# Will this change to a Trainium2 kernel pass its check?

The kernel runs 3 model parts in a row (unet, mamba780, pythia1b) on the 8 cores of one Trainium2 chip. It is written with Tile and Bass and kept as a source tree under src/, which a build step joins into one file. The check builds it, runs it in the instruction-level simulator with the race detector on, and compares the outputs with a reference. The source before the change passes.

## The change

~~~diff
--- a/src/common/consts.py
+++ b/src/common/consts.py
@@ -30,6 +30,7 @@
     g.affine_select(out=by_group, in_=by_group, compare_op=OP.not_equal, fill=1.0, base=0, pattern=[[0, 4], [-1, 4], [0, 8]], channel_multiplier=1)
     g.memset(s.identf[:], 0.0)
     diagonal(nc, s.identf[:], 128, 1.0)
+    g.memset(s.ones[:], 1.0)
     g.memset(s.mhalf[:], -0.5)
     g.memset(s.epsc[:, 0:1], 0.0)
     g.memset(s.epsc[:, 1:2], 1e-6)
@@ -49,7 +50,6 @@
 def third(k):
     nc, s = k.nc, k.s
     g = nc.gpsimd
-    g.memset(s.ones[:], 1.0)
     g.memset(s.onesf[:], 1.0)
     g.memset(s.negmask[:], 0.0)
     g.affine_select(out=s.negmask[:], in_=s.negmask[:], compare_op=OP.is_ge, fill=NEG, base=0, pattern=[[1, 128]], channel_multiplier=-1)
--- a/src/common/exchange.py
+++ b/src/common/exchange.py
@@ -1,6 +1,6 @@
 from contextlib import contextmanager
 from src.common.types import GROUP
-LOCAL = 2
+LOCAL = 3
 @contextmanager
 def opened(k, outs, pieces):
     with k.tc.collective(replica_groups=GROUP, shared_outs=outs, sems=pieces + LOCAL) as cc:
--- a/src/common/stream.py
+++ b/src/common/stream.py
@@ -6,11 +6,17 @@
         for dst, src in parts:
             k.nc.sync.dma_start(out=dst, in_=src).then_inc(k.ring[slot], 16)
         done[(k.ring[slot], 16 * len(parts))] = [tensor[:]]
-def now(k, name, loads, queue=None):
-    done, q = {}, queue or k.nc.sync
+def now(k, name, loads):
+    done = {}
     with k.tc.tile_critical(name=name, done=done):
-        for slot, tensor, parts in loads:
+        issue(k, done, loads)
+def start(k, x, vectors, weights):
+    done = {}
+    with k.tc.tile_critical(name="first_loads", done=done):
+        issue(k, done, x)
+        for slot, tensor, parts in vectors:
             for dst, src in parts:
-                q.dma_start(out=dst, in_=src).then_inc(k.ring[slot], 16)
+                k.nc.scalar.dma_start(out=dst, in_=src).then_inc(k.ring[slot], 16)
             done[(k.ring[slot], 16 * len(parts))] = [tensor[:]]
+        issue(k, done, weights, [(k.ring[slot], 16 * len(parts))])
 
--- /dev/null
+++ b/src/common/warm.py
@@ -0,0 +1,5 @@
+def warm(k, n, bank):
+    for _ in range(n):
+        m = k.nc.tensor.matmul(k.bank(bank), lhsT=k.s.ident[:], rhs=k.s.ones[:, 0:1].broadcast_to([128, 512]), start=True, stop=True)
+    m.then_inc(k.pe, 1)
+
--- a/src/loads.py
+++ b/src/loads.py
@@ -10,9 +10,10 @@
 def by_chunk(w, src):
     return [(w[:], src.rearrange("(c p) n -> p c n", p=128))]
 def start(k):
+    return [(0, k.s.xt, [(k.s.xt[:], k.i["unet_x"][:, :].rearrange("(a p) c -> p a c", p=128))])]
+def first(k):
     s, i = k.s, k.i
-    return [(0, s.xt, [(s.xt[:], i["unet_x"][:, :].rearrange("(a p) c -> p a c", p=128))]),
-            (1, s.wc1, taps(s.wc1, i["unet_w_c1"])),
+    return [(1, s.wc1, taps(s.wc1, i["unet_w_c1"])),
             (2, s.kn, [(s.kn[:], i["pythia1b_k_past"][:, 0].rearrange("b s e -> s b e"))])]
 def conv0(k):
     s, i = k.s, k.i
@@ -26,21 +27,18 @@
             (6, s.wo0, [(s.wo0[:], by_head[0])]), (7, s.wo1, [(s.wo1[:], by_head[1])])]
 def qkv(k):
     s, i = k.s, k.i
-    return [(8, s.wdt, repeated(s.wdt, i["mamba780_w_dt"][:, :])), (9, s.wu, repeated(s.wu, k.own(i["mamba780_w_u"][:, :], 384)))]
+    return [(8, s.wdt, repeated(s.wdt, i["mamba780_w_dt"][:, :])), (9, s.wu, repeated(s.wu, k.own(i["mamba780_w_u"][:, :], 384))),
+            (10, s.wbc, repeated(s.wbc, i["mamba780_w_u"][:, 3072:3328]))]
 def scores(k):
     s, i = k.s, k.i
-    return [(10, s.wbc, repeated(s.wbc, i["mamba780_w_u"][:, 3072:3328])), (11, s.wz, repeated(s.wz, i["mamba780_w_z"][:, :]))]
-def proj(k):
-    s, i = k.s, k.i
-    return [(0, s.wmo, by_chunk(s.wmo, i["mamba780_w_o"][:, :]))]
+    return [(11, s.wz, repeated(s.wz, i["mamba780_w_z"][:, :])), (3, s.pk, by_chunk(s.pk, i["pythia1b_w_k"][:, :])),
+            (4, s.pv, by_chunk(s.pv, i["pythia1b_w_v"][:, :])), (0, s.wmo, by_chunk(s.wmo, i["mamba780_w_o"][:, :]))]
 def project(k):
     s, i = k.s, k.i
-    return [(1, s.pup, by_chunk(s.pup, i["pythia1b_w_up"][:, :])), (3, s.pk, by_chunk(s.pk, i["pythia1b_w_k"][:, :]))]
+    return [(1, s.pup, by_chunk(s.pup, i["pythia1b_w_up"][:, :])), (2, s.po, by_chunk(s.po, i["pythia1b_w_o"][:, :]))]
 def tail(k):
     s, i = k.s, k.i
-    return [(4, s.pv, by_chunk(s.pv, i["pythia1b_w_v"][:, :])), (5, s.val, [(s.val[:], i["pythia1b_v_past"][:, 0].rearrange("b s e -> s b e"))])]
+    return [(5, s.val, [(s.val[:], i["pythia1b_v_past"][:, 0].rearrange("b s e -> s b e"))])]
 def down(k, first, last):
     return [(6 + n, k.s.pdown, [(k.s.pdown[:, 2 * n : 2 * n + 2, :], k.i["pythia1b_w_down"][256 * n : 256 * n + 256, :].rearrange("(c p) n -> p c n", p=128))]) for n in range(first, last)]
-def norm(k):
-    return [*down(k, 1, 4), (0, k.s.po, by_chunk(k.s.po, k.i["pythia1b_w_o"][:, :]))]
 
--- a/src/mamba/intake.py
+++ b/src/mamba/intake.py
@@ -2,27 +2,37 @@
 from src.common.types import FN, OP
 from src.mamba.config import CHUNKS, CUT, D, EPS, ORDER, OUT, T, UH
 def chunk(s, c):
-    return getattr(s, f"xf{c % 5}")[:, c // 5, :] if c < 10 else s.xe[:, c - 10, :]
+    return getattr(s, f"xf{c % 5}")[:, c // 5, :]
+def prepare(k):
+    g, s = k.nc.gpsimd, k.s
+    g.memset(s.sel5[:], 0.0)
+    g.affine_select(out=s.sel5[:], in_=s.sel5[:], compare_op=OP.not_equal, fill=1.0, base=0, pattern=[[-1, 5], [1, 128]], channel_multiplier=-5)
+    g.memset(s.u[:, :, UH - 3 : UH], 0.0)
+    g.memset(s.ones96[:], 1.0)
 def local_moves(k):
     nc, s = k.nc, k.s
-    nc.gpsimd.memset(s.u[:, :, UH - 3 : UH], 0.0)
-    nc.gpsimd.memset(s.ones96[:], 1.0)
-    for c in ORDER[0:10]:
-        n = 26 if c < 6 else 25
-        nc.sync.dma_start(out=s.xe[c // 2 : 5 * (n - 1) + c // 2 + 1 : 5, c % 2, :], in_=chunk(s, c)[0:n])
     nc.sync.dma_start(out=k.y0d[:, 1280:1536], in_=k.y0d[:, 0:256])
     mine = bass.ds(k.pid * OUT, OUT)
     nc.sync.dma_start(out=s.xres24[:], in_=k.y0d[CUT:T, mine])
     nc.sync.dma_start(out=s.xres[:], in_=k.y0d[0:T, mine].rearrange("(a p) c -> p a c", p=128))
     nc.sync.dma_start(out=k.o[0][:, :], in_=k.y0d[:, 0:1280])
+def repeat(k):
+    for n in range(2):
+        for a in range(5):
+            m = k.nc.tensor.matmul(k.bank(n, 128, T), lhsT=k.s.sel5[:, a, :], rhs=chunk(k.s, 2 * a + n)[0:26], start=a == 0, stop=a == 4)
+        m.then_inc(k.pe, 1)
 def gains(k):
     for i, c in enumerate(ORDER):
-        k.nc.vector.tensor_scalar(k.s.xg[:, c, :], chunk(k.s, c), k.s.gamf[:, c : c + 1], None, OP.mult).then_inc(k.dve, 1)
+        if c >= 10:
+            k.nc.vector.wait_ge(k.pe, i)
+        k.nc.vector.tensor_scalar(k.s.xg[:, c, :], chunk(k.s, c) if c < 10 else k.bank(c - 10, 128, T), k.s.gamf[:, c : c + 1], None, OP.mult).then_inc(k.dve, 1)
 def squares(k):
     for i, c in enumerate(ORDER):
         if i >= 4:
             k.nc.scalar.wait_ge(k.pe, i - 3)
-        k.nc.scalar.activation(k.s.sq[:, i % 4, :], chunk(k.s, c), FN.Square).then_inc(k.act, 1)
+        if c >= 10:
+            k.nc.scalar.wait_ge(k.dve, i + 1)
+        k.nc.scalar.activation(k.s.sq[:, i % 4, :], chunk(k.s, c) if c < 10 else k.bank(c - 10, 128, T), FN.Square).then_inc(k.act, 1)
 def summed(k, i):
     k.nc.tensor.wait_ge(k.act, i + 1)
     for tt in range(3):
--- a/src/mamba/plan.py
+++ b/src/mamba/plan.py
@@ -9,7 +9,7 @@
     *[(f"xf{n}", "late", 2560 + 1536 * n, (128, 2, 384), BF) for n in range(5)],
     *[(f"mgall{n}", "late", 6144 * (n % 2), (128, 8, 384), BF) for n in range(3)],
     ("xg", "act", 0, (128, 12, 384), BF),
-    ("xe", "act", 9216, (128, 2, 384), BF),
+    ("sel5", "act", 9216, (26, 5, 128), BF),
     ("act5", "act", 10752, (128, 5, 384), BF),
     ("gate", "act", 14592, (128, 3, 384), BF),
     ("rbc", "act", 16896, (128, 384), F32),
--- a/src/mamba/project.py
+++ b/src/mamba/project.py
@@ -4,9 +4,9 @@
 from src.mamba.config import CHUNKS, CUT, ORDER, T, TAIL, UH
 BANK = (4, 5, 0, 1, 4)
 CONV = (2, 7, 6, 2, 7)
-READY = (11, 12, 16, 18, 21)
+READY = (13, 14, 18, 20, 23)
 SCALED = (15, 16, 17, 18, 26)
-DONE = (19, 20, 22, 23, 25)
+DONE = (21, 22, 24, 25, 27)
 CONV_FREE = (0, 0, 0, 15, 16)
 def taps(k):
     for t in range(5):
@@ -28,6 +28,8 @@
             m = t.matmul(k.bank(CONV[n], 128, T), lhsT=s.dtap[:, n, j, :], rhs=s.u[:, n, UH - 3 + j : UH - 3 + j + T], start=j == 0, stop=j == 3)
         m.then_inc(k.pe, 1)
     for i, c in enumerate(ORDER):
+        if i == 10:
+            intake.repeat(k)
         t.wait_ge(k.dve, i + 1)
         last = [tile(0, c, i), tile(1, c, i), t.matmul(k.bank(6, 96, T), lhsT=s.wdt96[:, c, :], rhs=s.xg[:, c, :], start=i == 0, stop=i == CHUNKS - 1)]
         if i == CHUNKS - 1:
@@ -36,6 +38,7 @@
         if i:
             intake.summed(k, i - 1)
     intake.summed(k, CHUNKS - 1)
+    t.wait_ge(k.act, 12)
     whole(2)
     intake.spread(k)
     whole(3)
@@ -55,14 +58,14 @@
         v.wait_ge(k.pe, READY[n])
         v.tensor_mul(s.u[:, n, UH : UH + T], k.bank(BANK[n], 128, T), s.rbc[:]).then_inc(k.dve, 1)
     intake.gains(k)
-    intake.root(k, pe=15, dve=12)
+    intake.root(k, pe=17, dve=12)
     v.wait_ge(k.act, 13)
     v.tensor_mul(s.rem[:], k.bank(6, 96, T), s.rbc[0:96]).then_inc(k.dve, 1)
     for n in range(4):
         scaled(n)
     steps.running_sum(k, act=14, dve=18)
     scaled(4)
-    v.wait_ge(k.pe, 24)
+    v.wait_ge(k.pe, 26)
     v.tensor_tensor(s.gate24[:], k.bank(5, 128, 3 * TAIL).rearrange("p (n t) -> p n t", n=3), s.rbc[:, CUT:T].unsqueeze(1).broadcast_to([128, 3, TAIL]), OP.mult).then_inc(k.dve, 1)
 def scalar_engine(k):
     s, a = k.s, k.nc.scalar
@@ -70,7 +73,7 @@
         a.wait_ge(k.pe, DONE[n])
         a.activation(s.act5[:, n, :], k.bank(CONV[n], 128, T), FN.Silu).then_inc(k.act, 1)
     intake.squares(k)
-    a.wait_ge(k.pe, 17)
+    a.wait_ge(k.pe, 19)
     a.copy(s.rbc[:], k.bank(3, 128, T)).then_inc(k.act, 1)
     steps.positive(k, dve=14)
     for n in range(4):
@@ -80,10 +83,10 @@
     silu(4)
 def project(k, loads):
     s = k.s
-    x = [getattr(s, f"xf{n}")[:] for n in range(5)] + [s.xe[:]]
-    done = {(k.pe, 25): [s.wu[:], s.wbc[:], s.wz[:], s.wdt96[:], s.dtap[:], s.ones[:], s.identf[:], s.u[:], s.sq[:], s.rt[:], s.xg[:], *k.whole(*range(8))],
-            (k.act, 20): [*x, s.act5[:], s.gate24[:], s.dtv[:], s.sq[:], s.rbc[:], s.dtc[:], *k.whole(2, 6, 7)],
-            (k.dve, 27): [*x, s.xg[:], s.gamf[:], s.u[:], s.rem[:], s.run[:], s.parts[:], s.hi[:], s.rt[:], s.rbc[:], s.gate24[:], s.ones96[:], s.dtc[:], *k.whole(0, 4, 5, 6, 7)],
+    x = [getattr(s, f"xf{n}")[:] for n in range(5)] + [s.sel5[:]]
+    done = {(k.pe, 27): [*x, s.wu[:], s.wbc[:], s.wz[:], s.wdt96[:], s.dtap[:], s.ones[:], s.identf[:], s.u[:], s.sq[:], s.rt[:], s.xg[:], *k.whole(*range(8))],
+            (k.act, 20): [*x[:5], s.act5[:], s.gate24[:], s.dtv[:], s.sq[:], s.rbc[:], s.dtc[:], *k.whole(0, 2, 6, 7)],
+            (k.dve, 27): [*x[:5], s.xg[:], s.gamf[:], s.u[:], s.rem[:], s.run[:], s.parts[:], s.hi[:], s.rt[:], s.rbc[:], s.gate24[:], s.ones96[:], s.dtc[:], *k.whole(0, 4, 5, 6, 7)],
             (k.pool, 1): [s.rt[:], s.mhalf[:]]}
     with k.tc.tile_critical(name="mamba_project", done=done):
         stream.issue(k, done, loads, [(k.dve, 10)])
--- a/src/schedule.py
+++ b/src/schedule.py
@@ -9,8 +9,7 @@
         mamba(k)
         pythia(k)
 def unet(k):
-    stream.now(k, "first_loads", loads.start(k))
-    stream.now(k, "unet_vectors", vectors.residues(k), k.nc.scalar)
+    stream.start(k, loads.start(k), vectors.residues(k), loads.first(k))
     consts.first(k)
     consts.second(k)
     k.read_index()
@@ -30,8 +29,9 @@
     u_at.attend(k, loads.scores(k))
     steps.prepare(k)
     vectors.turn_pythia(k)
+    m_in.prepare(k)
     cache.turn_keys(k, 8, 12, (4, 5))
-    proj.output(k, loads.proj(k))
+    proj.output(k)
 def mamba(k):
     m_in.local_moves(k)
     m_pr.project(k, loads.project(k))
@@ -43,7 +43,7 @@
     ssd.gate(k, 2)
     ssd.grams(k)
 def pythia(k):
-    p_in.norm(k, loads.norm(k))
+    p_in.norm(k, loads.down(k, 1, 4))
     for a in range(2):
         ssd.pair(k, a)
         m_out.send(k, a)
--- a/src/unet/conv.py
+++ b/src/unet/conv.py
@@ -2,6 +2,7 @@
 from src.common.groupnorm import constants, scale_and_bias
 from src.common.types import FN, OP
 from src.common.vectors import UNET
+from src.common.warm import warm
 from src.unet.config import BIAS, SCALE, T, TAPS
 from src.unet.intake import pieces, silu
 ORDER = (1, 0, 2)
@@ -40,8 +41,8 @@
     h, out = pieces(k, src), pieces(k, dst)
     with exchange.opened(k, [p[:] for p in out], 5) as cc:
         used = [*constants(s), *k.whole(0, 2, 7)]
-        done = {(k.pe, 9): [w[:], *(p[:] for p in h), s.qsel[:], s.vrow_u[:], s.rsel[:], s.pb[:], *([s.ident[:], s.x0a[:], s.x0q[:], s.x0b[:]] if which else [])],
-                (k.pool, 1): used}
+        done = {(k.pe, 9): [w[:], *(p[:] for p in h), s.qsel[:], s.vrow_u[:], s.rsel[:], s.pb[:], *([s.x0a[:], s.x0q[:], s.x0b[:]] if which else [])],
+                (k.pe, 10): [s.ident[:], s.ones[:], *k.whole(6)], (k.pool, 1): used}
         if which:
             done |= {(k.dve, 12): [s.hla[:], *used], (k.act, 4): [s.hlb[:], s.x1a[:], s.x1b[:], s.pb[:], *used]}
         else:
@@ -52,6 +53,7 @@
             a.wait_ge(k.pe, 5)
             a.copy(s.pb[:], k.bank(2)).then_inc(k.act, 1)
             scale_and_bias(k, (1, k.bank(1, 128, 128), 6), (0, k.bank(0), 8), vg, vb, pe=8, dve=0, pool=0)
+            warm(k, 14, 6)
             if which:
                 a.wait_ge(k.pe, 7)
                 a.copy(s.x1b[:], k.bank(3, 32)).then_inc(k.act, 1)
--- a/src/unet/intake.py
+++ b/src/unet/intake.py
@@ -2,6 +2,7 @@
 from src.common.groupnorm import constants, scale_and_bias
 from src.common.types import FN
 from src.common.vectors import UNET, turn_residues
+from src.common.warm import warm
 from src.unet.config import BIAS, SCALE, T
 def pieces(k, which):
     return [getattr(k.s, f"h{which}{n}") for n in range(5)]
@@ -17,7 +18,7 @@
     out = pieces(k, "a")
     with exchange.opened(k, [p[:] for p in out], 5) as cc:
         used = [*constants(s), *k.whole(0, 2, 7)]
-        done = {(k.pe, 5): [s.xt[:], s.ident[:], s.vrow_u[:]], (k.act, 3): [s.x0a[:], s.x0b[:], s.x0q[:]], (k.act, 4): [s.hla[:]], (k.act, 5): [s.hlb[:], *used], (k.dve, 12): [*used, *k.whole(6)], (k.pool, 1): used}
+        done = {(k.pe, 5): [s.xt[:], s.vrow_u[:]], (k.pe, 6): [s.ident[:], s.ones[:], *k.whole(6)], (k.act, 3): [s.x0a[:], s.x0b[:], s.x0q[:]], (k.act, 4): [s.hla[:]], (k.act, 5): [s.hlb[:], *used], (k.dve, 12): used, (k.pool, 1): used}
         with k.tc.tile_critical(name="unet_intake", done=done):
             for g in range(4):
                 m = t.matmul(k.bank(1, 128, 128)[32 * g : 32 * g + 32], lhsT=s.xt[:, g, 4:160:5], rhs=s.ident[:], start=True, stop=True)
@@ -34,6 +35,7 @@
                 nc.scalar.wait_ge(sem, count)
                 nc.scalar.copy(dst[:], src).then_inc(k.act, 1)
             scale_and_bias(k, (1, k.bank(1, 128, 128), 1), (0, k.bank(0), 2), UNET.index("g_r1"), UNET.index("b_r1"), pe=4, dve=0, pool=0, vectors=4)
+            warm(k, 18, 6)
             silu(k, (11, 12))
         exchange.gather(k, cc, exchange.channels(out, s.hla, s.hlb, T))
 
--- a/src/unet/plan.py
+++ b/src/unet/plan.py
@@ -31,9 +31,9 @@
     ("negm", "act", 39040, (128, 12), BF),
     ("rec", "act", 39072, (128, 12), F32),
     ("vaug", "act", 39168, (128, 4, 3, 66), BF),
-    ("y0a", "act", 33408, (128, 512), BF),
-    ("y0b", "act", 34432, (32, 512), BF),
-    ("y0tok", "act", 35456, (128, 4, 160), BF),
+    ("y0b", "w_unet", 12288, (32, 512), BF),
+    ("y0tok", "w_unet", 13312, (128, 4, 160), BF),
+    ("y0a", "w_unet", 14592, (128, 512), BF),
     ("pt0", "late", 2560, (128, 4, 512), BF),
     ("pt1", "late", 6656, (128, 4, 512), BF),
     ("mixtok0", "w_unet", 0, (128, 4, 64), BF),
--- a/src/unet/proj.py
+++ b/src/unet/proj.py
@@ -1,8 +1,8 @@
-from src.common import exchange, stream
+from src.common import exchange
 from src.common.types import OP
 from src.common.vectors import UNET
 from src.unet.config import T
-def output(k, loads):
+def output(k):
     nc, s = k.nc, k.s
     t, v, a = nc.tensor, nc.vector, nc.scalar
     steps = [(s.wos[:, i, :], s.mixs_all[:].rearrange("p r f -> p (r f)")[:, i * T : i * T + T]) for i in range(4)]
@@ -13,7 +13,6 @@
         done = {(k.pe, 2): [s.wos[:], s.wo0[:], s.wo1[:], s.mixs_all[:], s.mix0_all[:], s.mix1_all[:]], (k.pe, 5): [s.qsel[:], s.pb[:], s.ident[:]],
                 (k.dve, 1): [s.y0a[:]], (k.dve, 2): [s.y0b[:], s.x1a[:], s.x1b[:], s.uvec[:], *k.whole(0, 2)], (k.act, 3): [s.y0tok[:], s.pb[:], *k.whole(2, 4, 5)]}
         with k.tc.tile_critical(name="unet_proj", done=done):
-            stream.issue(k, done, loads, [(k.pe, 1)])
             for lo, hi in ((0, 4), (4, 12), (12, 20)):
                 for n in range(lo, hi):
                     m = t.matmul(k.bank(2)[32 * (n % 4) : 32 * (n % 4) + 32], lhsT=steps[n][0][:, 4:160:5], rhs=steps[n][1], start=n < 4, stop=n >= 16)
~~~

## Review

The diff adds warm, which writes bank 6 and increments k.pe, inside unet/intake.py and unet/conv.py right after scale_and_bias. Where is scale_and_bias defined, and which lines wait on k.pe across src/?

~~~text
$ grep -rnE 'scale_and_bias|wait_ge\((k\.pe|sem)|def bank|def whole' src
src/mamba/intake.py:24:            k.nc.scalar.wait_ge(k.pe, i - 3)
src/mamba/intake.py:33:    k.nc.vector.wait_ge(k.pe, pe)
src/mamba/output.py:16:        nc.vector.wait_ge(k.pe, 2)
src/mamba/tail.py:39:        a.wait_ge(k.pe, 1)
src/mamba/tail.py:42:        v.wait_ge(k.pe, 2)
src/mamba/tail.py:44:        v.wait_ge(k.pe, 3)
src/mamba/tail.py:48:            v.wait_ge(k.pe, 4 + b)
src/mamba/tail.py:55:        v.wait_ge(k.pe, 7)
src/mamba/tail.py:63:        v.wait_ge(k.pe, 8)
src/mamba/project.py:20:    def whole(n):
src/mamba/project.py:55:        v.wait_ge(k.pe, READY[n])
src/mamba/project.py:65:    v.wait_ge(k.pe, 24)
src/mamba/project.py:70:        a.wait_ge(k.pe, DONE[n])
src/mamba/project.py:73:    a.wait_ge(k.pe, 17)
src/mamba/ssd.py:11:        nc.vector.wait_ge(k.pe, 1)
src/mamba/ssd.py:21:        nc.scalar.wait_ge(k.pe, 1)
src/mamba/ssd.py:40:            nc.scalar.wait_ge(k.pe, 1 + 2 * j)
src/mamba/ssd.py:48:        v.wait_ge(k.pe, 4)
src/pythia/intake.py:34:        v.wait_ge(k.pe, 1)
src/pythia/output.py:17:            v.wait_ge(k.pe, 1)
src/pythia/output.py:32:            v.wait_ge(k.pe, 1)
src/pythia/cache.py:15:                nc.vector.wait_ge(k.pe, i + 1)
src/pythia/cache.py:18:                nc.scalar.wait_ge(k.pe, i + 1)
src/pythia/heads.py:53:    v.wait_ge(k.pe, 1)
src/pythia/heads.py:55:    v.wait_ge(k.pe, 2)
src/pythia/heads.py:62:    v.wait_ge(k.pe, 3)
src/pythia/heads.py:64:    v.wait_ge(k.pe, 5)
src/pythia/heads.py:66:    v.wait_ge(k.pe, 6)
src/pythia/heads.py:74:    v.wait_ge(k.pe, 8)
src/pythia/heads.py:78:    v.wait_ge(k.pe, 9)
src/common/kit.py:14:    def bank(self, b, rows=128, cols=512, at=0):
src/common/kit.py:17:    def whole(self, *numbers):
src/common/arena.py:28:def banks(nc):
src/common/stream.py:4:        k.nc.sync.wait_ge(sem, value)
src/common/groupnorm.py:3:def scale_and_bias(k, first, second, vg, vb, pe, dve, pool, vectors=0):
src/common/groupnorm.py:8:        v.wait_ge(k.pe, ready)
src/common/groupnorm.py:15:        v.wait_ge(k.pe, vectors)
src/common/groupnorm.py:26:    v.wait_ge(k.pe, pe + 1)
src/unet/proj.py:26:            a.wait_ge(k.pe, 1)
src/unet/proj.py:31:                v.wait_ge(k.pe, 2 + tile)
(60 lines in all)
~~~

The grep placed scale_and_bias at src/common/groupnorm.py:3, with k.pe waits at lines 8, 15 and 26, and bank helpers in common/kit.py. Which engines and PSUM banks does scale_and_bias use, does it touch bank 6, and does its last reader precede the new matmuls into bank 6?

~~~text
$ cat -n src/common/groupnorm.py | sed -n '1,45p'
1	from src.common.types import OP
2	from src.unet.config import BIAS, GROUP, MG, MV, RSTD, SCALE, ST, VAR
3	def scale_and_bias(k, first, second, vg, vb, pe, dve, pool, vectors=0):
4	    nc, n, start = k.nc, k.s.nrm, dve
5	    v, t = nc.vector, nc.tensor
6	    for i, (tile, ap, ready) in enumerate((first, second)):
7	        st, mv = n[:, ST + 6 * tile : ST + 6 * tile + 6], n[:, MV + 3 * tile : MV + 3 * tile + 3]
8	        v.wait_ge(k.pe, ready)
9	        v.bn_stats(st, ap).then_inc(k.dve, 1)
10	        v.wait_ge(k.dve, dve + 3 * i + 1)
11	        v.bn_aggr(mv[:, 0:2], st).then_inc(k.dve, 1)
12	        v.wait_ge(k.dve, dve + 3 * i + 2)
13	        v.scalar_tensor_tensor(mv[:, 2:3], mv[:, 0:1], mv[:, 0:1], mv[:, 1:2], OP.mult, OP.add).then_inc(k.dve, 1)
14	    if vectors:
15	        v.wait_ge(k.pe, vectors)
16	        v.tensor_copy(k.s.uvec[:], k.bank(6, 128, 32).rearrange("p (n r) -> p r n", n=2)[:, 0:10, :]).then_inc(k.dve, 1)
17	        dve += 1
18	    parts = [(k.s.ga, n[:, MV : MV + 3 : 2]), (k.s.gb, n[:, MV + 3 : MV + 6 : 2])]
19	    t.matmul(k.bank(7, 128, 2), lhsT=k.s.identf[:], rhs=k.s.epsc[:], start=True, stop=False)
20	    for i, tile in enumerate((first[0], second[0])):
21	        t.wait_ge(k.dve, start + 3 * i + 3)
22	        m = t.matmul(k.bank(7, 128, 2), lhsT=parts[tile][0][:], rhs=parts[tile][1], start=False, stop=i == 1)
23	    m.then_inc(k.pe, 1)
24	    mean, square = n[:, GROUP : GROUP + 1], n[:, GROUP + 1 : GROUP + 2]
25	    g, b = k.s.uvec[:, vg, :], k.s.uvec[:, vb, :]
26	    v.wait_ge(k.pe, pe + 1)
27	    v.tensor_copy(n[:, GROUP : GROUP + 2], k.bank(7, 128, 2)).then_inc(k.dve, 1)
28	    v.wait_ge(k.dve, dve + 7)
29	    v.scalar_tensor_tensor(n[:, VAR : VAR + 1], mean, mean, square, OP.mult, OP.subtract, reverse1=True).then_inc(k.dve, 1)
30	    v.tensor_scalar(n[:, MG : MG + 2], g, mean, None, OP.mult).then_inc(k.dve, 1)
31	    nc.gpsimd.wait_ge(k.dve, dve + 8)
32	    nc.gpsimd.tensor_tensor(n[:, RSTD : RSTD + 1], n[:, VAR : VAR + 1], k.s.mhalf[:], OP.pow).then_inc(k.pool, 1)
33	    v.wait_ge(k.dve, dve + 9)
34	    v.wait_ge(k.pool, pool + 1)
35	    rstd = n[:, RSTD : RSTD + 1]
36	    v.tensor_scalar(n[:, SCALE : SCALE + 2], g, rstd, None, OP.mult)
37	    for tile in range(2):
38	        v.scalar_tensor_tensor(n[:, BIAS + tile : BIAS + tile + 1], n[:, MG + tile : MG + tile + 1], rstd, b[:, tile : tile + 1],
39	                               OP.mult, OP.subtract, reverse1=True).then_inc(k.dve, 1)
40	def constants(s):
41	    return [s.nrm[:], s.uvec[:], s.ga[:], s.gb[:], s.mhalf[:], s.identf[:], s.epsc[:]]
~~~

groupnorm.py shows the Tensor engine waiting only for k.dve start+3 and start+6 (line 21), while line 16 reads bank 6 as a later Vector instruction. Hazard: warm overwrites bank 6 before that copy finishes. Other hazards: k.pe counts, y0 placement, sel5, load order. With what arguments does unet/intake.py call it, and what stands ahead of warm on the Tensor engine?

~~~text
$ cat -n src/unet/intake.py | sed -n '1,45p'
1	from src.common import exchange
2	from src.common.groupnorm import constants, scale_and_bias
3	from src.common.types import FN
4	from src.common.vectors import UNET, turn_residues
5	from src.unet.config import BIAS, SCALE, T
6	def pieces(k, which):
7	    return [getattr(k.s, f"h{which}{n}") for n in range(5)]
8	def silu(k, dve):
9	    s, n = k.s, k.s.nrm
10	    for tile, (dst, src) in enumerate(((s.hla, k.bank(0)), (s.hlb, k.bank(3, 32)))):
11	        rows = slice(0, src.shape[0])
12	        k.nc.scalar.wait_ge(k.dve, dve[tile])
13	        k.nc.scalar.activation(dst[:], src, FN.Silu, bias=n[rows, BIAS + tile : BIAS + tile + 1], scale=n[rows, SCALE + tile : SCALE + tile + 1]).then_inc(k.act, 1)
14	def intake(k):
15	    nc, s = k.nc, k.s
16	    t = nc.tensor
17	    out = pieces(k, "a")
18	    with exchange.opened(k, [p[:] for p in out], 5) as cc:
19	        used = [*constants(s), *k.whole(0, 2, 7)]
20	        done = {(k.pe, 5): [s.xt[:], s.ident[:], s.vrow_u[:]], (k.act, 3): [s.x0a[:], s.x0b[:], s.x0q[:]], (k.act, 4): [s.hla[:]], (k.act, 5): [s.hlb[:], *used], (k.dve, 12): [*used, *k.whole(6)], (k.pool, 1): used}
21	        with k.tc.tile_critical(name="unet_intake", done=done):
22	            for g in range(4):
23	                m = t.matmul(k.bank(1, 128, 128)[32 * g : 32 * g + 32], lhsT=s.xt[:, g, 4:160:5], rhs=s.ident[:], start=True, stop=True)
24	            m.then_inc(k.pe, 1)
25	            for g in range(4):
26	                for r in range(4):
27	                    m = t.matmul(k.bank(0, 128, 128, 128 * g)[32 * r : 32 * r + 32], lhsT=s.xt[:, g, r:160:5], rhs=s.ident[:], start=True, stop=True)
28	            m.then_inc(k.pe, 1)
29	            for g in range(4):
30	                m = t.matmul(k.bank(3, 32, 128, 128 * g), lhsT=s.xt[:, g, 4:160:5], rhs=s.ident[:], start=True, stop=True)
31	            m.then_inc(k.pe, 1)
32	            turn_residues(k).then_inc(k.pe, 1)
33	            for dst, src, sem, count in ((s.x0q, k.bank(1, 128, 128), k.dve, 1), (s.x0a, k.bank(0), k.dve, 4), (s.x0b, k.bank(3, 32), k.pe, 3)):
34	                nc.scalar.wait_ge(sem, count)
35	                nc.scalar.copy(dst[:], src).then_inc(k.act, 1)
36	            scale_and_bias(k, (1, k.bank(1, 128, 128), 1), (0, k.bank(0), 2), UNET.index("g_r1"), UNET.index("b_r1"), pe=4, dve=0, pool=0, vectors=4)
37	            silu(k, (11, 12))
38	        exchange.gather(k, cc, exchange.channels(out, s.hla, s.hlb, T))
~~~

The same printed lines of groupnorm.py name k.bank(6, 128, 32) as the source of the copy, and the first grep put bank and whole at common/kit.py:14 and 17. Does k.bank(6, 128, 32) name the same bytes of PSUM as the first columns of the k.bank(6) that warm writes?

~~~text
$ cat -n src/common/kit.py | sed -n '1,45p'
1	import concourse.bass as bass
2	import numpy as np
3	class Kit:
4	    def __init__(self, tc, ins, outs, s, banks):
5	        self.tc, self.nc, self.i, self.o, self.s, self.banks = tc, tc.nc, ins, outs, s, banks
6	        self.pe, self.act, self.dve, self.pool = (tc.alloc_semaphore(n) for n in ("pe", "act", "dve", "pool"))
7	        self.ring = [tc.alloc_semaphore(f"load{n}") for n in range(12)]
8	        table = np.array([[1.0 - r % 2, r % 2] for r in range(8)], np.float32)
9	        self.halves = tc.nc.inline_tensor(table, name="half_of_pair")
10	    def read_index(self):
11	        nc = self.nc
12	        self.pid = nc.s_assert_within(nc.sync.partition_id(), 0, 7)
13	        self.pair = nc.s_assert_within((self.pid >> 1) * 64 + 1024, 1024, 1216)
14	    def bank(self, b, rows=128, cols=512, at=0):
15	        tensor, first = self.banks[b]
16	        return tensor[0:rows, first + at : first + at + cols]
17	    def whole(self, *numbers):
18	        return list({id(self.banks[b][0]): self.banks[b][0][:] for b in numbers}.values())
19	    def own(self, ap, n):
20	        cut = bass.ds(self.pid * n, n)
21	        return ap[cut] if ap.ndim == 1 else ap[:, cut]
22	    def own_row(self):
23	        return bass.ds(self.pid, 1)
24	    def shared(self, ap):
25	        cut = bass.ds(self.pair, 64)
26	        return ap[cut] if ap.ndim == 1 else ap[:, cut]
~~~

Lines 32 to 36 of unet/intake.py run turn_residues, then scale_and_bias with dve=0 and vectors=4, and the diff puts warm right after line 36; kit.py gives both bank 6 views the same first column. Where does turn_residues write, and which lines list bank 6 and s.ones?

~~~text
$ grep -rnE 'def turn_residues|bank\(6|whole\(.*6|s\.ones\[|s\.ones\b|LOCAL|sems|"y0[ab]|"y0tok|"w_unet"|"ones"' src
src/mamba/intake.py:29:        m = k.nc.tensor.matmul(k.bank(7, 128, 1, tt), lhsT=k.s.sq[:, i % 4, 128 * tt : 128 * tt + 128], rhs=k.s.ones[:, 0:1], start=i == 0 and tt == 0, stop=i == CHUNKS - 1,
src/mamba/output.py:9:    done = {(k.pe, 2): [s.mg24all[:], s.ss24all[:], s.onesf[:], s.wmo[:]], (k.dve, 2): [s.y1t[:], s.r24[:], s.xres24[:], *k.whole(6, 7)], (k.pool, 1): [s.r24[:], s.mhalf[:]]}
src/mamba/output.py:13:            m = nc.tensor.matmul(k.bank(6, TAIL, OUT), lhsT=s.mg24all[:, c // 3, TAIL * (c % 3) : TAIL * (c % 3) + TAIL], rhs=s.wmo[:, c, :], start=c == 0, stop=c == 23)
src/mamba/output.py:21:        nc.vector.scalar_tensor_tensor(s.y1t[:], k.bank(6, TAIL, OUT), s.r24[:, 1:2], s.xres24[:], OP.mult, OP.add).then_inc(k.dve, 1)
src/mamba/tail.py:9:    every = [s.parts[:], s.pexp[:], s.act5[:], s.vdt[:], s.dtt[:], s.g24[:], s.ex24[:], s.m24[:], s.q24[:], s.ones[:], s.ident[:]]
src/mamba/tail.py:10:    done = {(k.pe, 8): [*every, s.nsel[:], s.negmask[:], s.dtv[:], s.identf[:], *k.whole(0, 2, 4, 5, 6)], (k.act, 1): [s.ex24[:], *k.whole(4)],
src/mamba/tail.py:11:            (k.dve, 11): [s.mg24[:]], (k.dve, 13): [*every, s.sel[:], s.w24[:], s.gate24[:], s.skipv[:], s.vm[:], s.ss24[:], *k.whole(0, 2, 5, 6)]}
src/mamba/tail.py:17:            t.matmul(out, lhsT=s.ones[0:96, :], rhs=s.pexp[:], start=True, stop=False)
src/mamba/tail.py:21:            m = t.matmul(k.bank(6, 128, HEADS, 8 * b), lhsT=s.dtv[0:HEADS, 128 * b : 128 * b + 128], rhs=s.identf[0:HEADS, 0:HEADS], start=True, stop=True)
src/mamba/tail.py:37:            m = t.matmul(k.bank(6, 1, TAIL, 32), lhsT=s.ones[:, 0:1], rhs=s.q24[:, n, :], start=n == 0, stop=n == 2)
src/mamba/tail.py:43:        v.tensor_copy(s.dtt[:], k.bank(6, 128, 24).rearrange("p (b h) -> p b h", h=8)[:, :, 0:HEADS]).then_inc(k.dve, 1)
src/mamba/tail.py:64:        v.tensor_copy(s.ss24[:], k.bank(6, 1, TAIL, 32)).then_inc(k.dve, 1)
src/mamba/project.py:32:        last = [tile(0, c, i), tile(1, c, i), t.matmul(k.bank(6, 96, T), lhsT=s.wdt96[:, c, :], rhs=s.xg[:, c, :], start=i == 0, stop=i == CHUNKS - 1)]
src/mamba/project.py:60:    v.tensor_mul(s.rem[:], k.bank(6, 96, T), s.rbc[0:96]).then_inc(k.dve, 1)
src/mamba/project.py:84:    done = {(k.pe, 25): [s.wu[:], s.wbc[:], s.wz[:], s.wdt96[:], s.dtap[:], s.ones[:], s.identf[:], s.u[:], s.sq[:], s.rt[:], s.xg[:], *k.whole(*range(8))],
src/mamba/project.py:85:            (k.act, 20): [*x, s.act5[:], s.gate24[:], s.dtv[:], s.sq[:], s.rbc[:], s.dtc[:], *k.whole(2, 6, 7)],
src/mamba/project.py:86:            (k.dve, 27): [*x, s.xg[:], s.gamf[:], s.u[:], s.rem[:], s.run[:], s.parts[:], s.hi[:], s.rt[:], s.rbc[:], s.gate24[:], s.ones96[:], s.dtc[:], *k.whole(0, 4, 5, 6, 7)],
src/mamba/ssd.py:27:    done = {(k.pe, 5): [s.sel[:], s.nsel[:], s.parts[:], s.ident[:], s.negmask[:], s.vdt[:], s.ones[:], *used, *k.whole(0, 2, 4)],
src/mamba/ssd.py:58:            m = t.matmul(k.bank(4, 128, 1, 200 + 4 * tt), lhsT=s.msq[:, 128 * tt : 128 * tt + 128], rhs=s.ones[:, 0:1], start=a == 0 and tt == 0, stop=a == 2,
src/pythia/plan.py:3:    ("pdown", "w_unet", 0, (128, 8, 2048), BF),
src/pythia/plan.py:17:    ("hwm", "w_unet", 32768, (128, 16, 24), F32),
src/pythia/heads.py:9:            m = t.matmul(k.bank(6, 128, B, B * n), lhsT=w[:, c, 128 * e : 128 * e + 128], rhs=s.ha[:, c, :], start=c == 0, stop=c == CHUNKS - 1)
src/pythia/heads.py:32:        t.matmul(k.bank(6, B, 1, S), lhsT=s.prod[:, e, :], rhs=s.onesf[:, 0:1], start=e == 0, stop=e == 1)
src/pythia/heads.py:34:    t.matmul(k.bank(6, B, S), lhsT=s.st[:], rhs=s.identf[:], start=True, stop=True).then_inc(k.pe, 1)
src/pythia/heads.py:39:    t.matmul(k.bank(5, 128, B, 32), lhsT=s.ones[0:B, :], rhs=s.dg[:], start=True, stop=True).then_inc(k.pe, 1)
src/pythia/heads.py:43:            m = t.matmul(k.bank(6, 128, 1, B * e + b), lhsT=s.val[:, b, 128 * e : 128 * e + 128], rhs=s.ptk[:, b : b + 1], start=True, stop=True)
src/pythia/heads.py:67:    v.reduce_max(s.sm[:, 0:1], k.bank(6, B, S + 1), axis=X, negate=True).then_inc(k.dve, 1)
src/pythia/heads.py:80:    v.tensor_tensor(s.mixk[:], s.mixf[:], k.bank(6, 128, 2 * B).rearrange("p (e b) -> p e b", b=B), OP.add).then_inc(k.dve, 1)
src/pythia/heads.py:85:            (k.pe, 9): [s.pswap[:], s.identf[:], s.ones[:], s.onesf[:], s.kt[:], s.val[:], *inner, *k.whole(5)],
src/pythia/heads.py:86:            (k.dve, 15): [*inner, s.vp[:], s.rtmp[:], s.sm[:], s.pex[:], s.mixf[:], s.up[:], s.mixk[:], *k.whole(5, 6, 7)],
src/pythia/heads.py:92:        nc.scalar.activation(s.pex[:], k.bank(6, B, S + 1), FN.Exp, bias=s.sm[:, 0:1], accum_out=s.sm[:, 1:2]).then_inc(k.act, 1)
src/common/arena.py:5:    "w_unet": (0, 34560),
src/common/consts.py:5:    ("ones", "const", 768, (128, 128), BF),
src/common/consts.py:52:    g.memset(s.ones[:], 1.0)
src/common/vectors.py:30:def turn_residues(k):
src/common/vectors.py:34:            m = k.nc.tensor.matmul(k.bank(6, 128, 10, 16 * n)[32 * q : 32 * q + 32], lhsT=s.vrow_u[:, 4 if n else q : 160 : 5], rhs=s.ident[0:10, 0:10], start=True, stop=True)
src/common/vectors.py:43:    k.nc.tensor.matmul(k.bank(6, 128, 6), lhsT=k.s.vrow_h[:], rhs=k.s.ident[0:6, 0:6], start=True, stop=True)
src/common/vectors.py:44:    k.nc.vector.tensor_copy(k.s.vu[:], k.bank(6, 128, 6))
src/common/vectors.py:56:        t.matmul(k.bank(6, 128, 4, 4 * n), lhsT=s.vrow_t[:, 128 * n : 128 * n + 128], rhs=s.ident[0:4, 0:4], start=True, stop=True)
src/common/vectors.py:57:    t.matmul(k.bank(6, 128, 3, G_O), lhsT=s.vrow_g[:], rhs=s.ident[0:3, 0:3], start=True, stop=True)
(76 lines in all)
~~~

The first grep put banks at common/arena.py:28, and kit.py lines 14 to 18 take a bank and its tensor from that list. Does bank 6 share a tensor with another bank, so that a done entry for bank 6 also holds or frees that one?

~~~text
$ cat -n src/common/arena.py | sed -n '1,50p'
1	from types import SimpleNamespace
2	from src.common.types import BF, F32, P
3	TOTAL = 212480
4	ZONES = {
5	    "w_unet": (0, 34560),
6	    "w_mamba": (34560, 36256),
7	    "w_pythia": (70816, 77824),
8	    "late": (148640, 12288),
9	    "const": (160928, 10752),
10	    "act": (171680, 40800),
11	}
12	SIZE = {BF: 2, F32: 4}
13	def width(shape, dtype):
14	    n = SIZE[dtype]
15	    for d in shape[1:]:
16	        n *= d
17	    return n
18	def place(nc, plans):
19	    nc.alloc_sbuf_tensor("slab_head", [P, 8], F32)
20	    base = nc.sbuf_base + (-nc.sbuf_base) % 128
21	    nc.alloc_sbuf_tensor("slab", [P, (TOTAL + 128) // 4], F32)
22	    s = SimpleNamespace()
23	    for name, zone, offset, shape, dtype in (row for plan in plans for row in plan):
24	        start, size = ZONES[zone]
25	        assert offset % 32 == 0 and offset + width(shape, dtype) <= size, (name, offset, width(shape, dtype), size)
26	        setattr(s, name, nc.alloc_sbuf_tensor_at(name, list(shape), dtype, offset=base + start + offset))
27	    return s
28	def banks(nc):
29	    out = []
30	    for b in (0, 2):
31	        pair = nc.alloc_psum_tensor(f"bank{b}", [P, 1024], F32)
32	        out += [(pair, 0), (pair, 512)]
33	    return out + [(nc.alloc_psum_tensor(f"bank{b}", [P, 512], F32), 0) for b in range(4, 8)]
~~~

The diff calls warm in src/unet/conv.py after scale_and_bias with pe=8, and the new done entry there is k.pe at 10. Which banks and k.pe counts do the lines around it use, and does any Vector, Scalar or Pool instruction read bank 6 there?

~~~text
$ cat -n src/unet/conv.py | sed -n '1,75p'
1	from src.common import exchange, stream
2	from src.common.groupnorm import constants, scale_and_bias
3	from src.common.types import FN, OP
4	from src.common.vectors import UNET
5	from src.unet.config import BIAS, SCALE, T, TAPS
6	from src.unet.intake import pieces, silu
7	ORDER = (1, 0, 2)
8	def step(k, w, piece, r, n, tile):
9	    c, j = n // TAPS, ORDER[n % TAPS]
10	    lo, hi = max(0, 1 - j), T - max(0, j - 1)
11	    for q in range(4) if tile == 0 else ((6 * r + n) % 4,):
12	        m = k.nc.tensor.matmul(k.bank(2 * tile)[32 * q : 32 * q + 32, lo:hi], lhsT=w[:, j, 5 * c + r, 4 if tile else q : 160 : 5],
13	                               rhs=piece[:, c, lo + j - 1 : hi + j - 1], start=False, stop=6 * r + n >= (26 if tile else 29))
14	    return m
15	def tensor_engine(k, which, w, h):
16	    s, t = k.s, k.nc.tensor
17	    for q in range(4):
18	        t.matmul(k.bank(0)[32 * q : 32 * q + 32], lhsT=s.vrow_u[:, q:160:5], rhs=s.rsel[:, which : which + 1].broadcast_to([10, T]), start=True, stop=False)
19	        t.matmul(k.bank(2)[32 * q : 32 * q + 32], lhsT=s.vrow_u[:, 4:160:5], rhs=s.rsel[:, (2 if q else which) : (3 if q else which + 1)].broadcast_to([10, T]), start=True, stop=False)
20	    if which:
21	        t.matmul(k.bank(0), lhsT=s.ident[:], rhs=s.x0a[:], start=False, stop=False)
22	        t.matmul(k.bank(1, 128, 128), lhsT=s.ident[:], rhs=s.x0q[:], start=True, stop=False)
23	        t.matmul(k.bank(3, 32), lhsT=s.ident[0:32, 0:32], rhs=s.x0b[:], start=True, stop=False)
24	    for r, piece in enumerate(h):
25	        for n in range(6):
26	            m = step(k, w, piece, r, n, 1)
27	        m.then_inc(k.pe, 1)
28	        for n in range(6):
29	            if r == 4 and n == 4:
30	                t.wait_ge(k.act, 1)
31	                for g in range(4):
32	                    m = t.matmul(k.bank(1, 128, 128)[32 * g : 32 * g + 32], lhsT=s.qsel[:], rhs=s.pb[:, 128 * g : 128 * g + 128], start=not which, stop=True)
33	                m.then_inc(k.pe, 1)
34	                t.matmul(k.bank(3, 32), lhsT=s.qsel[:], rhs=s.pb[:], start=not which, stop=True).then_inc(k.pe, 1)
35	            m = step(k, w, piece, r, n, 0)
36	    m.then_inc(k.pe, 1)
37	def conv(k, which, w, src, dst, vg, vb, loads):
38	    nc, s, n = k.nc, k.s, k.s.nrm
39	    a = nc.scalar
40	    h, out = pieces(k, src), pieces(k, dst)
41	    with exchange.opened(k, [p[:] for p in out], 5) as cc:
42	        used = [*constants(s), *k.whole(0, 2, 7)]
43	        done = {(k.pe, 9): [w[:], *(p[:] for p in h), s.qsel[:], s.vrow_u[:], s.rsel[:], s.pb[:], *([s.ident[:], s.x0a[:], s.x0q[:], s.x0b[:]] if which else [])],
44	                (k.pool, 1): used}
45	        if which:
46	            done |= {(k.dve, 12): [s.hla[:], *used], (k.act, 4): [s.hlb[:], s.x1a[:], s.x1b[:], s.pb[:], *used]}
47	        else:
48	            done |= {(k.dve, 11): used, (k.act, 2): [s.hla[:]], (k.act, 3): [s.hlb[:], s.pb[:], *used]}
49	        with k.tc.tile_critical(name=f"unet_conv{which}", done=done):
50	            stream.issue(k, done, loads, [(k.pe, 4)])
51	            tensor_engine(k, which, w, h)
52	            a.wait_ge(k.pe, 5)
53	            a.copy(s.pb[:], k.bank(2)).then_inc(k.act, 1)
54	            scale_and_bias(k, (1, k.bank(1, 128, 128), 6), (0, k.bank(0), 8), vg, vb, pe=8, dve=0, pool=0)
55	            if which:
56	                a.wait_ge(k.pe, 7)
57	                a.copy(s.x1b[:], k.bank(3, 32)).then_inc(k.act, 1)
58	                a.wait_ge(k.dve, 4)
59	                a.copy(s.x1a[:], k.bank(0)).then_inc(k.act, 1)
60	                a.wait_ge(k.dve, 11)
61	                a.activation(s.hlb[:], k.bank(3, 32), FN.Identity, bias=n[0:32, BIAS + 1 : BIAS + 2], scale=n[0:32, SCALE + 1 : SCALE + 2]).then_inc(k.act, 1)
62	                nc.vector.wait_ge(k.act, 3)
63	                nc.vector.wait_ge(k.dve, 11)
64	                nc.vector.tensor_scalar(s.hla[:], k.bank(0), n[:, SCALE : SCALE + 1], n[:, BIAS : BIAS + 1], OP.mult, OP.add).then_inc(k.dve, 1)
65	            else:
66	                silu(k, (10, 11))
67	        exchange.gather(k, cc, exchange.channels(out, s.hla, s.hlb, T))
68	def first(k, loads):
69	    conv(k, 0, k.s.wc1, "a", "b", UNET.index("g_r2"), UNET.index("b_r2"), loads)
70	def second(k, loads):
71	    conv(k, 1, k.s.wc2, "b", "a", UNET.index("g_at"), UNET.index("b_at"), loads)
~~~

common/vectors.py:34 writes bank 6 for line 16 of groupnorm.py, arena.py gives banks 4 to 7 separate tensors, and conv.py shows no other reader of bank 6. Left open: loads moved into attend and y0 moved into w_unet. Which rows of the plans share those zones and offsets?

~~~text
$ grep -rnE '^    \*?\[?\("?(.*)"(w_unet|w_mamba|w_pythia)"' src
src/mamba/plan.py:3:    ("wz", "w_mamba", 0, (128, 12, 384), BF),
src/mamba/plan.py:4:    ("wmo", "w_mamba", 9216, (128, 24, 192), BF),
src/mamba/plan.py:5:    ("wu", "w_mamba", 18432, (128, 12, 384), BF),
src/mamba/plan.py:6:    ("wbc", "w_mamba", 27648, (128, 12, 256), BF),
src/mamba/plan.py:7:    ("wdt", "w_mamba", 33792, (128, 12, 6), BF),
src/mamba/plan.py:8:    ("wdt96", "w_mamba", 33952, (128, 12, 96), BF),
src/pythia/plan.py:3:    ("pdown", "w_unet", 0, (128, 8, 2048), BF),
src/pythia/plan.py:4:    ("pq", "w_pythia", 0, (128, 16, 256), BF),
src/pythia/plan.py:5:    ("pk", "w_pythia", 8192, (128, 16, 256), BF),
src/pythia/plan.py:6:    ("pv", "w_pythia", 16384, (128, 16, 256), BF),
src/pythia/plan.py:7:    ("pup", "w_pythia", 24576, (128, 16, 1024), BF),
src/pythia/plan.py:8:    ("kn", "w_pythia", 24576, (128, 24, 256), BF),
src/pythia/plan.py:9:    ("po", "w_pythia", 57344, (128, 2, 2048), BF),
src/pythia/plan.py:10:    ("kt", "w_pythia", 65536, (128, 2, 24, 128), BF),
src/pythia/plan.py:11:    ("val", "w_mamba", 18432, (128, 24, 256), BF),
src/pythia/plan.py:15:    ("hwa", "w_mamba", 33792, (128, 16, 24), F32),
src/pythia/plan.py:16:    ("ha", "w_mamba", 35328, (128, 16, 24), BF),
src/pythia/plan.py:17:    ("hwm", "w_unet", 32768, (128, 16, 24), F32),
src/pythia/plan.py:20:    ("qkv", "w_mamba", 30720, (128, 6, 24), F32),
src/pythia/plan.py:21:    ("qb", "w_mamba", 31296, (128, 2, 24), BF),
src/pythia/plan.py:22:    ("rtmp", "w_mamba", 31392, (128, 2, 24), F32),
src/pythia/plan.py:23:    ("prod", "w_mamba", 31584, (128, 2, 24), F32),
src/pythia/plan.py:24:    ("st", "w_mamba", 31776, (128, 24), F32),
src/pythia/plan.py:25:    ("pex", "w_mamba", 31872, (24, 129), F32),
src/pythia/plan.py:26:    ("pp", "w_mamba", 32416, (24, 130), BF),
src/pythia/plan.py:27:    ("sm", "w_mamba", 32704, (24, 4), F32),
src/pythia/plan.py:28:    ("ptk", "w_mamba", 32736, (128, 24), BF),
src/pythia/plan.py:29:    ("dg", "w_mamba", 32800, (24, 24), BF),
src/pythia/plan.py:30:    ("mixf", "w_mamba", 32864, (128, 2, 24), F32),
src/pythia/plan.py:31:    ("mixk", "w_mamba", 33056, (128, 2, 24), BF),
src/pythia/plan.py:32:    ("hid", "w_mamba", 33152, (128, 8, 24), BF),
src/pythia/plan.py:33:    ("up", "w_pythia", 0, (128, 8, 24), F32),
src/pythia/plan.py:34:    ("part", "w_pythia", 768, (128, 384), F32),
src/pythia/plan.py:35:    ("parts8", "w_pythia", 2304, (128, 8, 48), F32),
src/pythia/plan.py:36:    ("fsum", "w_pythia", 3840, (128, 48), F32),
src/pythia/plan.py:37:    ("xb", "w_pythia", 4064, (24, 256), F32),
src/pythia/plan.py:38:    ("bsl", "w_pythia", 5088, (24, 2, 256), BF),
src/pythia/plan.py:39:    ("xsl", "w_pythia", 6112, (24, 256), BF),
src/pythia/plan.py:40:    ("res", "w_pythia", 6624, (24, 256), BF),
src/pythia/plan.py:41:    ("out2", "w_pythia", 8192, (24, 2048), BF),
(59 lines in all)
~~~

src/common/stream.py heads the load changes, and the diff adds a wait on the last vector ring before the weights in start. What does issue do with its waits list, and can the Sync queue of the first section block on a ring that nothing raises?

~~~text
$ cat -n src/common/stream.py | sed -n '1,20p'
1	SLOTS = 12
2	def issue(k, done, loads, gate=()):
3	    for sem, value in gate:
4	        k.nc.sync.wait_ge(sem, value)
5	    for slot, tensor, parts in loads:
6	        for dst, src in parts:
7	            k.nc.sync.dma_start(out=dst, in_=src).then_inc(k.ring[slot], 16)
8	        done[(k.ring[slot], 16 * len(parts))] = [tensor[:]]
9	def now(k, name, loads, queue=None):
10	    done, q = {}, queue or k.nc.sync
11	    with k.tc.tile_critical(name=name, done=done):
12	        for slot, tensor, parts in loads:
13	            for dst, src in parts:
14	                q.dma_start(out=dst, in_=src).then_inc(k.ring[slot], 16)
15	            done[(k.ring[slot], 16 * len(parts))] = [tensor[:]]
~~~

The printed lines leave open how the check treats an access pair that no semaphore orders, on which the bank 6 hazard rests. Which file and lines of the library or its pages describe the race detector and what it counts as ordered between engines?

~~~text
$ grep -rnE '[Rr]ace.?[Dd]etect|data race|happens.before|vector clock' docs
(library or docs, not printed)
~~~

issue makes Sync wait on every gate pair, and the vectors' ring is raised from the Scalar queue, so start likely does not block; the docs grep pointed to docs/trainium-docs/memories/02-psum.md:189 and 206. What do those lines say of a matmul and a Vector read of one bank without an order?

~~~text
$ cat -n docs/trainium-docs/memories/02-psum.md | sed -n '183,215p'
(library or docs, not printed)
~~~

Rows of pk at 8192 and pv at 16384 in w_pythia end at 24576, where pup and kn begin, and the cut listing did not show the rows of unet/plan.py that the diff names. Which tiles lie in w_unet beside the new y0b, y0tok and y0a at 12288 to 15616, and does any unet tile lie in w_pythia?

~~~text
$ cat -n src/unet/plan.py | sed -n '1,55p'
1	from src.common.types import BF, F32
2	TENSORS = [
3	    ("wc1", "w_unet", 0, (128, 3, 10, 160), BF),
4	    ("wc2", "w_unet", 9600, (128, 3, 10, 160), BF),
5	    ("wqkv", "w_unet", 19200, (128, 10, 576), BF),
6	    ("wo0", "w_unet", 30720, (64, 8, 160), BF),
7	    ("wo1", "late", 0, (64, 8, 160), BF),
8	    ("wos", "w_unet", 33280, (64, 4, 160), BF),
9	    *[(f"ha{n}", "act", 2048 * n, (128, 2, 512), BF) for n in range(5)],
10	    *[(f"hb{n}", "act", 10240 + 2048 * n, (128, 2, 512), BF) for n in range(5)],
11	    ("mix0_all", "w_unet", 4096, (64, 8, 512), BF),
12	    ("mix1_all", "act", 10240, (64, 8, 512), BF),
13	    ("mixs_all", "act", 18432, (64, 8, 256), BF),
14	    ("x1a", "act", 22528, (128, 512), F32),
15	    ("x1b", "act", 24576, (32, 512), F32),
16	    ("x0a", "act", 26624, (128, 512), BF),
17	    ("x0b", "act", 27648, (32, 512), BF),
18	    ("x0q", "act", 28672, (128, 128), BF),
19	    ("hla", "act", 28928, (128, 512), BF),
20	    ("hlb", "act", 29952, (32, 512), BF),
21	    ("pb", "act", 30976, (128, 512), BF),
22	    ("qtmp", "act", 30976, (64, 256), F32),
23	    ("nrm", "act", 32000, (128, 32), F32),
24	    ("xt", "act", 32128, (128, 4, 160), BF),
25	    ("q0", "act", 33408, (65, 512), BF),
26	    ("q1", "act", 34432, (65, 512), BF),
27	    ("qs", "act", 35456, (65, 256), BF),
28	    ("k0", "act", 35968, (65, 512), BF),
29	    ("k1", "act", 36992, (65, 512), BF),
30	    ("ks", "act", 38016, (65, 512), BF),
31	    ("negm", "act", 39040, (128, 12), BF),
32	    ("rec", "act", 39072, (128, 12), F32),
33	    ("vaug", "act", 39168, (128, 4, 3, 66), BF),
34	    ("y0a", "act", 33408, (128, 512), BF),
35	    ("y0b", "act", 34432, (32, 512), BF),
36	    ("y0tok", "act", 35456, (128, 4, 160), BF),
37	    ("pt0", "late", 2560, (128, 4, 512), BF),
38	    ("pt1", "late", 6656, (128, 4, 512), BF),
39	    ("mixtok0", "w_unet", 0, (128, 4, 64), BF),
40	    ("mixtok1", "w_unet", 512, (128, 4, 64), BF),
41	    ("mixtoks", "w_unet", 1024, (128, 2, 64), BF),
42	    ("mix0", "w_unet", 1280, (64, 512), BF),
43	    ("mix1", "w_unet", 2304, (64, 512), BF),
44	    ("mixs", "w_unet", 3328, (64, 256), BF),
45	]
~~~

unet/plan.py shows mix0_all ending at 4096+8192=12288 and wqkv starting at 19200, so the new y0 tiles clear both; the psum page says the detector raises on unordered accesses by two engines to one bank and quadrant. Does the check report the bank 6 pair in unet_intake?

## Verdict

1. The change adds 18 warm matmuls to bank 6 in unet_intake, moves the x and weight loads, moves y0 into w_unet, and replaces xe by sel5 matmuls.
2. Before, turn_residues wrote bank 6 (common/vectors.py:34) and raised k.pe to 4; Vector waited for 4 and copied bank 6 to uvec (groupnorm.py:15-16). The old body of unet_intake has no Tensor write to bank 6 after that copy; k.dve 12 released the bank to later users.
3. Now warm follows scale_and_bias. With dve=0, Tensor waits at line 21 for k.dve 3 and 6, three increments per tile. The copy is the next Vector increment, 3+3+1=7, and warm contains no wait.
4. So k.dve 6 admits both the group matmul and warm, while the copy may still read 20 of the first 32 columns of bank 6. Both views start at the same column (kit.py:14-16) and cover all four quadrants. No semaphore orders the read before the write: the risk that weighs most, and it fires.
5. In conv, vectors is 0 and conv.py:37-67 has no bank 6 reader, so warm is harmless there on those lines.
6. mix0_all ends at 12288, y0 occupies 12288 to 15616, and wqkv starts at 19200; wc2 lies under y0, and its release was not followed to the end.
7. Still open: the mamba counts, sel5, the Sync queue order, LOCAL=3 and s.ones. They weigh less than step 4, whose fault is certain on the lines read.

Forecast: data race.

## The check

~~~text
tile_stack_unet_mamba780_pythia1b.py: 33 modules, 1478 lines
E   concourse.bass_interp.WorkerRaceCondition: Worker process crashed during simulation: 1 (exit code 1), 2 (exit code 1), 3 (exit code 1), 4 (exit code 1), 5 (exit code 1), 6 (exit code 1), 7 (exit code 1), 8 (exit code 1)
E   Worker 1 raised bass_rust.PsumBankConflict: PSUM bank conflict (core 0): PE WRITE(bank6) and the earlier DVE READ(bank6) both use PSUM bank 6, partitions 0-31, and nothing orders them: the earlier instruction is DVE instruction #9 and engine PE is only synchronized with DVE instructions through #8. Two engines may not access one 2048-byte PSUM bank within the same 32-partition quadrant at the same time, reads included and whether or not their bytes overlap (here partitions 0-127 on DVE and 0-127 on PE): the bank is one single-ported RAM per partition and the hardware does not arbitrate. On trn2 the NEFF runs to completion and NRT reports TRAINIUM_NC_ERROR_TYPE_PSUM_COLLISION (NRT_EXEC_COMPLETED_WITH_ERR, code 1004), a colliding read can return corrupted data and a colliding Activation or DVE write is mostly dropped; measured for every pairing of a PE write, an Activation read or write and a DVE read or write in one block, clean across quadrants and across banks. Order the two with a semaphore wait, or put them on different banks. (neuron-cc's scheduler fences such pairs, in a pas
E   Prior Instruction I-422 : DVE TensorCopy wait:S[pe]>=4 out=[dt.float32@timed_kernel/uvec_111_set:[[20, 128], [1, 20]]] in=[dt.float32@bank6_set:[[512, 128], [1, 10], [16, 2]]]  update:S[dve]++1 layer=timed_kernel
E   Current Instruction I-440 :  PE Matmult out=[dt.float32@bank6_set:[[512, 128], [1, 512]]] in=[dt.bfloat16@timed_kernel/ones_96_set:[[128, 128], [0, 512]], dt.bfloat16@timed_kernel/ident_94_set:[[128, 128], [1, 128]]] start_tensor_calc=True stop_tensor_calc=True tile_size=(128, 128) tile_position=(0, 0)  layer=timed_kernel
E   Prior READ AP: PhysicalAccessPattern(ap=[[512, 128], [1, 10], [16, 2]], offset=0, dtype=dt.float32, dynamic_ap_info=None, memref='bank6', memsetref='bank6_set', shape_register=None, bass_ap=None)
E   Current WRITE AP: PhysicalAccessPattern(ap=[[512, 128], [1, 512]], offset=0, dtype=dt.float32, dynamic_ap_info=None, memref='bank6', memsetref='bank6_set', shape_register=None, bass_ap=None)
E   Prior Instruction Traceback:
E     File "test_sim_stack_unet_mamba780_pythia1b.py", line 1161, in test_tile_stack_unet_mamba780_pythia1b
E       _rtest()
E     File "test_sim_stack_unet_mamba780_pythia1b.py", line 867, in test_tile_stack_unet_mamba780_pythia1b
E       _ret = tile_stack_unet_mamba780_pythia1b_kernel(tc, ins, outs)
E     File "src/main.py:27, in tile_stack_unet_mamba780_pythia1b_kernel
E       schedule__run(k)
E     File "src/schedule.py:8, in schedule__run
E       schedule__unet(k)
E     File "src/schedule.py:17, in schedule__unet
E       unet_intake__intake(k)
E     File "src/unet/intake.py:37, in unet_intake__intake
E       common_groupnorm__scale_and_bias(k, (1, k.bank(1, 128, 128), 1), (0, k.bank(0), 2), common_vectors__UNET.index("g_r1"), common_vectors__UNET.index("b_r1"), pe=4, dve=0, pool=0, vectors=4)
E     File "src/common/groupnorm.py:16, in common_groupnorm__scale_and_bias
E       v.tensor_copy(k.s.uvec[:], k.bank(6, 128, 32).rearrange("p (n r) -> p r n", n=2)[:, 0:10, :]).then_inc(k.dve, 1)
E   Current Instruction Traceback:
E     File "test_sim_stack_unet_mamba780_pythia1b.py", line 1161, in test_tile_stack_unet_mamba780_pythia1b
E       _rtest()
E     File "test_sim_stack_unet_mamba780_pythia1b.py", line 867, in test_tile_stack_unet_mamba780_pythia1b
E       _ret = tile_stack_unet_mamba780_pythia1b_kernel(tc, ins, outs)
E     File "src/main.py:27, in tile_stack_unet_mamba780_pythia1b_kernel
E       schedule__run(k)
E     File "src/schedule.py:8, in schedule__run
E       schedule__unet(k)
E     File "src/schedule.py:17, in schedule__unet
E       unet_intake__intake(k)
E     File "src/unet/intake.py:38, in unet_intake__intake
E       common_warm__warm(k, 18, 6)
E     File "src/common/warm.py:3, in common_warm__warm
E       m = k.nc.tensor.matmul(k.bank(bank), lhsT=k.s.ident[:], rhs=k.s.ones[:, 0:1].broadcast_to([128, 512]), start=True, stop=True)
E   (The other workers' errors are in this exception's `raised`, and on stderr.)
1 failed
~~~

## Finding the cause

The check reported the bank 6 pair in unet_intake: the copy at groupnorm.py:16 and the matmul at common/warm.py:3. The patch makes Tensor wait for that copy before warm. Does the changed kernel then pass, with the points left open also put to the test?

The message names a PE write and an earlier DVE read of bank 6, with DVE instruction 9 unordered and PE synchronized through 8. The read is the copy to uvec at src/common/groupnorm.py:16, run because unet/intake.py passes vectors=4. Its k.dve increment is the seventh: three for each of two tiles, then one. The Tensor engine waits for k.dve 3 and 6 at line 21, issues the group matmul, and goes straight on to warm, whose first matmul at src/common/warm.py:3 writes all of bank 6. The line of the change that set it off is warm(k, 18, 6) in src/unet/intake.py:38. A Tensor wait for k.dve 7 orders the copy first; the copy itself waits for k.pe 4, raised by turn_residues earlier, so no cycle arises.

~~~diff
--- a/src/unet/intake.py
+++ b/src/unet/intake.py
@@ -35,6 +35,7 @@
                 nc.scalar.wait_ge(sem, count)
                 nc.scalar.copy(dst[:], src).then_inc(k.act, 1)
             scale_and_bias(k, (1, k.bank(1, 128, 128), 1), (0, k.bank(0), 2), UNET.index("g_r1"), UNET.index("b_r1"), pe=4, dve=0, pool=0, vectors=4)
+            t.wait_ge(k.dve, 7)
             warm(k, 18, 6)
             silu(k, (11, 12))
         exchange.gather(k, cc, exchange.channels(out, s.hla, s.hlb, T))
~~~

The bank 6 conflict in unet_intake should be gone, since k.dve 7 comes from the copy itself. The kernel likely passes; the mamba counts, load order and y0 placement were not fully read, so a later failure there remains possible.

~~~text
tile_stack_unet_mamba780_pythia1b.py: 33 modules, 1479 lines
E   concourse.bass_interp.WorkerFailure: Worker process crashed during simulation: 2 (exit code 1), 3 (exit code 1), 4 (exit code 1), 5 (exit code 1), 6 (exit code 1), 7 (exit code 1), 8 (exit code 1)
E   Worker 2 raised RuntimeError: Attempt to read data for sbuf tensor timed_kernel/mix1_all_144 (id: 58) accessed memory that's potentially conflicting with
E     - timed_kernel/sel5_192 (debug: Some(OpDebugInfo(OpDebugInfoData { op_name: None, tensorizer_id: None, filename: Some("tile_stack_unet_mamba780_pythia1b.py"), lineno: Some(1302), bass_funcname: Some("common_arena__place"), kernel_name: Some("test_tile_stack_unet_mamba780_pythia1b:timed_kernel"), 
E    [len(self.mem_ids) = 184]
E   caused by RuntimeError: in instruction I-1579: OpDebugInfo(OpDebugInfoData { op_name: None, tensorizer_id: None, filename: Some("tile_stack_unet_mamba780_pythia1b.py"), lineno: Some(1152), bass_funcname: Some("unet_proj__output"), kernel_name: Some("test_tile_stack_unet_mamba780_pythia1b:timed_kernel"), 
E   (The other workers' errors are in this exception's `raised`, and on stderr.)
1 failed
~~~

The bank 6 conflict is gone; the new failure is a read of mix1_all in unet/proj.py over bytes last written through sel5. sel5 takes 5*128*2=1280 bytes from act 9216 to 10496, past mix1_all at 10240. Which mamba tiles occupy act around 9216, and where do u and ones96 lie?

~~~text
$ cat -n src/mamba/plan.py | sed -n '1,75p'
1	from src.common.types import BF, F32
2	TENSORS = [
3	    ("wz", "w_mamba", 0, (128, 12, 384), BF),
4	    ("wmo", "w_mamba", 9216, (128, 24, 192), BF),
5	    ("wu", "w_mamba", 18432, (128, 12, 384), BF),
6	    ("wbc", "w_mamba", 27648, (128, 12, 256), BF),
7	    ("wdt", "w_mamba", 33792, (128, 12, 6), BF),
8	    ("wdt96", "w_mamba", 33952, (128, 12, 96), BF),
9	    *[(f"xf{n}", "late", 2560 + 1536 * n, (128, 2, 384), BF) for n in range(5)],
10	    *[(f"mgall{n}", "late", 6144 * (n % 2), (128, 8, 384), BF) for n in range(3)],
11	    ("xg", "act", 0, (128, 12, 384), BF),
12	    ("sel5", "act", 9216, (26, 5, 128), BF),
13	    ("act5", "act", 10752, (128, 5, 384), BF),
14	    ("gate", "act", 14592, (128, 3, 384), BF),
15	    ("rbc", "act", 16896, (128, 384), F32),
16	    ("parts", "act", 18432, (96, 384), BF),
17	    ("vdt", "act", 19200, (128, 3, 384), BF),
18	    ("gt", "act", 21504, (128, 768), BF),
19	    ("mloc", "act", 23040, (128, 3, 384), BF),
20	    ("xres", "act", 25344, (128, 3, 192), BF),
21	    ("y1", "act", 26496, (128, 3, 192), BF),
22	    ("u", "act", 27648, (128, 5, 400), BF),
23	    ("sq", "act", 31648, (128, 4, 384), BF),
24	    ("dtv", "act", 34720, (96, 384), F32),
25	    ("run", "act", 36256, (96, 384), F32),
26	    ("rem", "act", 37792, (96, 384), F32),
27	    ("hi", "act", 39328, (96, 384), BF),
28	    ("rt", "act", 40096, (128, 8), F32),
29	    ("dtt", "act", 40128, (128, 3, 6), F32),
30	    ("pexp", "act", 40224, (96, 6, 24), BF),
31	    ("gate24", "act", 40512, (128, 3, 24), F32),
32	    ("xres24", "late", 10240, (24, 192), BF),
33	    ("ones96", "late", 10624, (96, 384), F32),
34	    ("g24", "act", 27648, (128, 3, 24), BF),
35	    ("ex24", "act", 27808, (128, 3, 6, 24), BF),
36	    ("m24", "act", 28672, (128, 3, 6, 24), BF),
37	    ("w24", "act", 29536, (128, 3, 24), F32),
38	    ("q24", "act", 29824, (128, 3, 24), BF),
39	    ("mg24", "act", 29984, (128, 3, 24), BF),
40	    ("ss24", "act", 30144, (1, 24), F32),
41	    ("mg24all", "act", 30240, (128, 8, 72), BF),
42	    ("ss24all", "act", 31392, (8, 24), F32),
43	    ("y1t", "act", 31488, (24, 192), BF),
44	    ("r24", "act", 31872, (24, 2), F32),
45	    ("dx", "act", 27648, (128, 2, 768), BF),
46	    ("mm", "act", 30720, (128, 2, 768), BF),
47	    ("wtmp", "act", 33792, (128, 384), F32),
48	    ("msq", "act", 35328, (128, 384), BF),
49	    ("ssrow", "act", 36096, (128, 3), F32),
50	    ("ssall", "act", 36128, (128, 8, 3), F32),
51	    ("r2", "act", 36224, (128, 6), F32),
52	]
~~~

In src/schedule.py the diff puts m_in.prepare ahead of turn_keys and proj.output. Which steps lie between attend, prepare and mamba's project, so that the bytes a moved sel5 needs can be told free from its memset on?

~~~text
$ cat -n src/schedule.py | sed -n '1,60p'
1	from src import loads
2	from src.common import consts, stream, vectors
3	from src.mamba import intake as m_in, output as m_out, project as m_pr, ssd, steps, tail as m_tail
4	from src.pythia import cache, heads, intake as p_in, output as p_out
5	from src.unet import attention as u_at, conv, intake as u_in, proj, qkv as u_qkv
6	def run(k):
7	    with k.tc.manual_schedule():
8	        unet(k)
9	        mamba(k)
10	        pythia(k)
11	def unet(k):
12	    stream.start(k, loads.start(k), vectors.residues(k), loads.first(k))
13	    consts.first(k)
14	    consts.second(k)
15	    k.read_index()
16	    stream.now(k, "unet_biases", vectors.heads(k))
17	    u_in.intake(k)
18	    conv.first(k, loads.conv0(k))
19	    stream.now(k, "mamba_vectors", vectors.mamba(k))
20	    consts.third(k)
21	    vectors.turn_heads(k)
22	    cache.turn_keys(k, 0, 4, (4, 5))
23	    conv.second(k, loads.conv1(k))
24	    stream.now(k, "pythia_vectors", vectors.pythia(k))
25	    vectors.turn_mamba(k)
26	    m_pr.taps(k)
27	    cache.turn_keys(k, 4, 8, (4, 5))
28	    u_qkv.project(k, loads.qkv(k))
29	    u_at.attend(k, loads.scores(k))
30	    steps.prepare(k)
31	    vectors.turn_pythia(k)
32	    m_in.prepare(k)
33	    cache.turn_keys(k, 8, 12, (4, 5))
34	    proj.output(k)
35	def mamba(k):
36	    m_in.local_moves(k)
37	    m_pr.project(k, loads.project(k))
38	    m_tail.tail(k, loads.tail(k))
39	    ssd.gate(k, 0)
40	    m_out.tail(k, loads.down(k, 0, 1))
41	    p_in.receive(k)
42	    ssd.gate(k, 1)
43	    ssd.gate(k, 2)
44	    ssd.grams(k)
45	def pythia(k):
46	    p_in.norm(k, loads.down(k, 1, 4))
47	    for a in range(2):
48	        ssd.pair(k, a)
49	        m_out.send(k, a)
50	    m_out.part(k, 0)
51	    ssd.pair(k, 2)
52	    m_out.send(k, 2)
53	    heads.heads(k)
54	    p_in.residual(k)
55	    p_out.down(k)
56	    m_out.part(k, 1)
57	    m_out.part(k, 2)
58	    p_out.finish(k)
59	    m_out.finish(k)
~~~

unet/plan.py is printed whole, pythia/plan.py in part; tiles of the act, const and late zones that other modules place are not all shown. Which rows of src/pythia lie in act, late and const, where a clear range for sel5 can be sought?

~~~text
$ grep -rnE '"(act|late|const)", ' src/pythia
src/pythia/plan.py:12:    ("yg", "const", 5184, (24, 2048), BF),
src/pythia/plan.py:13:    ("lst", "const", 9280, (24, 4, 6), F32),
src/pythia/plan.py:14:    ("lmv", "const", 9376, (24, 4), F32),
src/pythia/plan.py:18:    ("pn", "act", 36288, (24, 1536), BF),
src/pythia/plan.py:19:    ("hm", "act", 39360, (128, 16, 24), BF),
~~~

The consts module places tiles in the const zone, as the row of ones at const 768 showed, and its memsets run in unet. Which const rows exist, and is there a gap of 1280 bytes inside the 10752 bytes of that zone?

~~~text
$ cat -n src/common/consts.py | sed -n '1,62p'
1	from src.common.types import BF, F32, OP
2	TENSORS = [
3	    ("ident", "const", 0, (128, 128), BF),
4	    ("identf", "const", 256, (128, 128), F32),
5	    ("ones", "const", 768, (128, 128), BF),
6	    ("onesf", "const", 1024, (128, 8), F32),
7	    ("qsel", "const", 1056, (128, 32), BF),
8	    ("epsc", "const", 1120, (128, 2), F32),
9	    ("mhalf", "const", 1152, (128, 1), F32),
10	    ("negmask", "const", 1376, (128, 128), BF),
11	    ("sel", "const", 1632, (96, 6, 128), BF),
12	    ("nsel", "const", 3168, (96, 6), BF),
13	    ("pswap", "const", 3200, (128, 128), F32),
14	    ("dtap", "const", 5184, (128, 5, 4, 128), BF),
15	    ("rsel", "const", 1184, (10, 3), BF),
16	    ("ga", "late", 10752, (128, 128), F32),
17	    ("gb", "late", 11264, (128, 128), F32),
18	    ("gind", "late", 11776, (4, 128), F32),
19	]
20	NEG = -(2.0**100)
21	def diagonal(nc, t, width, fill, shift=0):
22	    nc.gpsimd.affine_select(out=t, in_=t, compare_op=OP.not_equal, fill=fill, base=-shift, pattern=[[-1, width]], channel_multiplier=1)
23	def first(k):
24	    nc, s = k.nc, k.s
25	    g = nc.gpsimd
26	    g.memset(s.ident[:], 0.0)
27	    diagonal(nc, s.ident[:], 128, 1.0)
28	    g.memset(s.gind[:], 0.0)
29	    by_group = s.gind[:].rearrange("g (a b c) -> g a b c", a=4, b=4)
30	    g.affine_select(out=by_group, in_=by_group, compare_op=OP.not_equal, fill=1.0, base=0, pattern=[[0, 4], [-1, 4], [0, 8]], channel_multiplier=1)
31	    g.memset(s.identf[:], 0.0)
32	    diagonal(nc, s.identf[:], 128, 1.0)
33	    g.memset(s.ones[:], 1.0)
34	    g.memset(s.mhalf[:], -0.5)
35	    g.memset(s.epsc[:, 0:1], 0.0)
36	    g.memset(s.epsc[:, 1:2], 1e-6)
37	    g.memset(s.vrow_h[:], 0.0)
38	    nc.tensor.matmul(k.bank(7, 128, 128), lhsT=s.gind[:], rhs=s.gind[:], start=True, stop=True)
39	    nc.vector.tensor_scalar(s.ga[:], k.bank(7, 128, 128), 1.0 / 40, None, OP.mult)
40	    nc.vector.tensor_scalar(s.gb[:], k.bank(7, 128, 128), 1.0 / 160, None, OP.mult)
41	def second(k):
42	    nc, s = k.nc, k.s
43	    g = nc.gpsimd
44	    g.memset(s.qsel[:], 0.0)
45	    for quarter in range(4):
46	        diagonal(nc, s.qsel[:], 32, 1.0, 32 * quarter)
47	    g.memset(s.rsel[:], 0.0)
48	    for n, row in ((0, 2), (0, 3), (1, 6)):
49	        g.affine_select(out=s.rsel[:, n : n + 1], in_=s.rsel[:, n : n + 1], compare_op=OP.not_equal, fill=1.0, base=-row, pattern=[[0, 1]], channel_multiplier=1)
50	def third(k):
51	    nc, s = k.nc, k.s
52	    g = nc.gpsimd
53	    g.memset(s.onesf[:], 1.0)
54	    g.memset(s.negmask[:], 0.0)
55	    g.affine_select(out=s.negmask[:], in_=s.negmask[:], compare_op=OP.is_ge, fill=NEG, base=0, pattern=[[1, 128]], channel_multiplier=-1)
56	    g.memset(s.sel[:], 0.0)
57	    g.memset(s.nsel[:], 0.0)
58	    for part in range(3):
59	        g.affine_select(out=s.sel[:], in_=s.sel[:], compare_op=OP.not_equal, fill=1.0, base=-32 * part, pattern=[[-1, 6], [0, 128]], channel_multiplier=1)
60	        g.affine_select(out=s.nsel[:], in_=s.nsel[:], compare_op=OP.not_equal, fill=-1.0, base=-32 * part, pattern=[[-1, 6]], channel_multiplier=1)
61	    g.memset(s.pswap[:], 0.0)
62	    diagonal(nc, s.pswap[:, 0:32], 32, -1.0, 32)
~~~

mix1_all starts at act 10240 and xg ends at 9216, so the 1280 bytes of sel5 do not fit between them; const and late look crowded. w_unet from 15616 is a candidate, since y0a ends there and wqkv starts at 19200. Which rows in src/ lie in w_unet?

~~~text
$ grep -rnE '"w_unet"|sel5|xe\b' src
src/mamba/intake.py:8:    g.memset(s.sel5[:], 0.0)
src/mamba/intake.py:9:    g.affine_select(out=s.sel5[:], in_=s.sel5[:], compare_op=OP.not_equal, fill=1.0, base=0, pattern=[[-1, 5], [1, 128]], channel_multiplier=-5)
src/mamba/intake.py:22:            m = k.nc.tensor.matmul(k.bank(n, 128, T), lhsT=k.s.sel5[:, a, :], rhs=chunk(k.s, 2 * a + n)[0:26], start=a == 0, stop=a == 4)
src/mamba/project.py:86:    x = [getattr(s, f"xf{n}")[:] for n in range(5)] + [s.sel5[:]]
src/mamba/plan.py:12:    ("sel5", "act", 9216, (26, 5, 128), BF),
src/pythia/plan.py:3:    ("pdown", "w_unet", 0, (128, 8, 2048), BF),
src/pythia/plan.py:17:    ("hwm", "w_unet", 32768, (128, 16, 24), F32),
src/common/arena.py:5:    "w_unet": (0, 34560),
src/unet/plan.py:3:    ("wc1", "w_unet", 0, (128, 3, 10, 160), BF),
src/unet/plan.py:4:    ("wc2", "w_unet", 9600, (128, 3, 10, 160), BF),
src/unet/plan.py:5:    ("wqkv", "w_unet", 19200, (128, 10, 576), BF),
src/unet/plan.py:6:    ("wo0", "w_unet", 30720, (64, 8, 160), BF),
src/unet/plan.py:8:    ("wos", "w_unet", 33280, (64, 4, 160), BF),
src/unet/plan.py:11:    ("mix0_all", "w_unet", 4096, (64, 8, 512), BF),
src/unet/plan.py:34:    ("y0b", "w_unet", 12288, (32, 512), BF),
src/unet/plan.py:35:    ("y0tok", "w_unet", 13312, (128, 4, 160), BF),
src/unet/plan.py:36:    ("y0a", "w_unet", 14592, (128, 512), BF),
src/unet/plan.py:39:    ("mixtok0", "w_unet", 0, (128, 4, 64), BF),
src/unet/plan.py:40:    ("mixtok1", "w_unet", 512, (128, 4, 64), BF),
src/unet/plan.py:41:    ("mixtoks", "w_unet", 1024, (128, 2, 64), BF),
src/unet/plan.py:42:    ("mix0", "w_unet", 1280, (64, 512), BF),
src/unet/plan.py:43:    ("mix1", "w_unet", 2304, (64, 512), BF),
src/unet/plan.py:44:    ("mixs", "w_unet", 3328, (64, 256), BF),
~~~

pdown covers w_unet from 0 to 32768, so those of its loads that write the bytes of a sel5 placed there have to follow the last use of sel5 in mamba's project. Which lines issue down, use pdown or use the tiles wc2 and wqkv that lie around 15616?

~~~text
$ grep -rnE 'pdown|loads\.down|s\.wc2|wqkv' src
src/pythia/output.py:8:        done = {(k.pe, 1): [s.pdown[:], s.hid[:], s.po[:], s.mixk[:]], (k.dve, 1): [s.part[:], *k.whole(7)]}
src/pythia/output.py:12:                    t.matmul(k.bank(7, 128, B, B * n), lhsT=s.pdown[:, c, 128 * n : 128 * n + 128], rhs=s.hid[:, c, :], start=n == 0 and c == 0, stop=False, skip_group_check=True)
src/pythia/plan.py:3:    ("pdown", "w_unet", 0, (128, 8, 2048), BF),
src/schedule.py:40:    m_out.tail(k, loads.down(k, 0, 1))
src/schedule.py:46:    p_in.norm(k, loads.down(k, 1, 4))
src/unet/plan.py:5:    ("wqkv", "w_unet", 19200, (128, 10, 576), BF),
src/unet/conv.py:73:    conv(k, 1, k.s.wc2, "b", "a", UNET.index("g_at"), UNET.index("b_at"), loads)
src/unet/attention.py:28:            m = t.matmul(k.bank(4 + tt // 2, 128, 192, 192 * (tt % 2)), lhsT=x[c % 5][:, c // 5, 128 * tt : 128 * tt + 128], rhs=s.wqkv[:, c, V_OWN : V_OWN + 192],
src/unet/attention.py:94:        done = {(k.pe, 16): [*(p[:] for p in pieces(k, "a")), s.wqkv[:]], (k.pe, 33): every, (k.act, 13): [s.mixs[:]], (k.act, 18): every,
src/unet/qkv.py:10:    done = {(k.pe, 3): [*(p[:] for p in h), s.wqkv[:], *k.whole(0, 2)], (k.act, 3): [s.ks[:], s.k0[:], s.k1[:], s.vu[:], *k.whole(0)],
src/unet/qkv.py:17:                    m = nc.tensor.matmul(k.bank(bank), lhsT=s.wqkv[:, 5 * c + r, at : at + 128], rhs=piece[:, c, :], start=r == 0 and c == 0, stop=r == 4 and c == 1)
src/loads.py:7:    return [(k.s.wqkv[:, :, own : own + 128], rows(k.own(src[:, :], 128), 10)), (k.s.wqkv[:, :, sh : sh + 64], rows(k.shared(src[:, :]), 10))]
src/loads.py:20:    return [(3, s.wc2, taps(s.wc2, i["unet_w_c2"])), (2, s.pq, by_chunk(s.pq, i["pythia1b_w_q"][:, :]))]
src/loads.py:25:    return [(4, s.wqkv, attention(k, "q", 0, 256) + attention(k, "k", 128, 320) + attention(k, "v", 384, 512)),
src/loads.py:43:    return [(6 + n, k.s.pdown, [(k.s.pdown[:, 2 * n : 2 * n + 2, :], k.i["pythia1b_w_down"][256 * n : 256 * n + 256, :].rearrange("(c p) n -> p c n", p=128))]) for n in range(first, last)]
~~~

In the diff project.py lists sel5 in the done entry of k.pe at 27, and schedule.py runs project before tail and output. Does the printed project body use sel5 only through that entry?

~~~text
$ cat -n src/mamba/project.py | sed -n '11,90p'
11	def taps(k):
12	    for t in range(5):
13	        for j in range(4):
14	            k.nc.gpsimd.tensor_scalar(k.s.dtap[:, t, j, :], k.s.ident[:], k.s.vm[:, 4 * t + j : 4 * t + j + 1], None, OP.mult)
15	def tensor_engine(k):
16	    s, t = k.s, k.nc.tensor
17	    def tile(n, c, i):
18	        w, at = (s.wu, 128 * n) if n < 3 else (s.wbc, 128 * (n - 3))
19	        return t.matmul(k.bank(BANK[n], 128, T), lhsT=w[:, c, at : at + 128], rhs=s.xg[:, c, :], start=i == 0, stop=i == CHUNKS - 1)
20	    def whole(n):
21	        for i, c in enumerate(ORDER):
22	            m = tile(n, c, i)
23	        m.then_inc(k.pe, 1)
24	    def conv(n):
25	        t.wait_ge(k.dve, SCALED[n])
26	        t.wait_ge(k.act, CONV_FREE[n])
27	        for j in range(4):
28	            m = t.matmul(k.bank(CONV[n], 128, T), lhsT=s.dtap[:, n, j, :], rhs=s.u[:, n, UH - 3 + j : UH - 3 + j + T], start=j == 0, stop=j == 3)
29	        m.then_inc(k.pe, 1)
30	    for i, c in enumerate(ORDER):
31	        if i == 10:
32	            intake.repeat(k)
33	        t.wait_ge(k.dve, i + 1)
34	        last = [tile(0, c, i), tile(1, c, i), t.matmul(k.bank(6, 96, T), lhsT=s.wdt96[:, c, :], rhs=s.xg[:, c, :], start=i == 0, stop=i == CHUNKS - 1)]
35	        if i == CHUNKS - 1:
36	            for m in last:
37	                m.then_inc(k.pe, 1)
38	        if i:
39	            intake.summed(k, i - 1)
40	    intake.summed(k, CHUNKS - 1)
41	    t.wait_ge(k.act, 12)
42	    whole(2)
43	    intake.spread(k)
44	    whole(3)
45	    conv(0), conv(1)
46	    t.wait_ge(k.dve, SCALED[0])
47	    whole(4)
48	    conv(2), conv(3)
49	    t.wait_ge(k.dve, SCALED[1])
50	    for n in range(3):
51	        for i, c in enumerate(ORDER):
52	            m = t.matmul(k.bank(5, 128, TAIL, TAIL * n), lhsT=s.wz[:, c, 128 * n : 128 * n + 128], rhs=s.xg[:, c, CUT:T], start=i == 0, stop=i == CHUNKS - 1)
53	    m.then_inc(k.pe, 1)
54	    conv(4)
55	def vector_engine(k):
56	    s, v = k.s, k.nc.vector
57	    def scaled(n):
58	        v.wait_ge(k.pe, READY[n])
59	        v.tensor_mul(s.u[:, n, UH : UH + T], k.bank(BANK[n], 128, T), s.rbc[:]).then_inc(k.dve, 1)
60	    intake.gains(k)
61	    intake.root(k, pe=17, dve=12)
62	    v.wait_ge(k.act, 13)
63	    v.tensor_mul(s.rem[:], k.bank(6, 96, T), s.rbc[0:96]).then_inc(k.dve, 1)
64	    for n in range(4):
65	        scaled(n)
66	    steps.running_sum(k, act=14, dve=18)
67	    scaled(4)
68	    v.wait_ge(k.pe, 26)
69	    v.tensor_tensor(s.gate24[:], k.bank(5, 128, 3 * TAIL).rearrange("p (n t) -> p n t", n=3), s.rbc[:, CUT:T].unsqueeze(1).broadcast_to([128, 3, TAIL]), OP.mult).then_inc(k.dve, 1)
70	def scalar_engine(k):
71	    s, a = k.s, k.nc.scalar
72	    def silu(n):
73	        a.wait_ge(k.pe, DONE[n])
74	        a.activation(s.act5[:, n, :], k.bank(CONV[n], 128, T), FN.Silu).then_inc(k.act, 1)
75	    intake.squares(k)
76	    a.wait_ge(k.pe, 19)
77	    a.copy(s.rbc[:], k.bank(3, 128, T)).then_inc(k.act, 1)
78	    steps.positive(k, dve=14)
79	    for n in range(4):
80	        silu(n)
81	    a.wait_ge(k.dve, 27)
82	    a.activation(s.gate24[:], s.gate24[:], FN.Silu).then_inc(k.act, 1)
83	    silu(4)
84	def project(k, loads):
85	    s = k.s
86	    x = [getattr(s, f"xf{n}")[:] for n in range(5)] + [s.sel5[:]]
87	    done = {(k.pe, 27): [*x, s.wu[:], s.wbc[:], s.wz[:], s.wdt96[:], s.dtap[:], s.ones[:], s.identf[:], s.u[:], s.sq[:], s.rt[:], s.xg[:], *k.whole(*range(8))],
88	            (k.act, 20): [*x[:5], s.act5[:], s.gate24[:], s.dtv[:], s.sq[:], s.rbc[:], s.dtc[:], *k.whole(0, 2, 6, 7)],
89	            (k.dve, 27): [*x[:5], s.xg[:], s.gamf[:], s.u[:], s.rem[:], s.run[:], s.parts[:], s.hi[:], s.rt[:], s.rbc[:], s.gate24[:], s.ones96[:], s.dtc[:], *k.whole(0, 4, 5, 6, 7)],
90	            (k.pool, 1): [s.rt[:], s.mhalf[:]]}
~~~

Project lists sel5 only in the done entry of k.pe 27, and schedule.py runs both down loads after project. The w_unet listing shows only wc2 and pdown over 15616 to 16896, and wc2 is used by conv.second, before prepare. Does sel5 placed there clear the mix1_all read?

The message names a read of mix1_all in unet/proj.py over bytes last written through sel5. The change places sel5 at act 9216 (mamba/plan.py:12) with 5*128*2=1280 bytes, so it ends at 10496, while mix1_all starts at 10240 (unet/plan.py:12): 256 bytes are shared. The change also puts m_in.prepare, which memsets sel5, at schedule.py:32, ahead of proj.output at line 34, which reads mix1_all. xg fills act 0 to 9216 (12*384*2) in project, so there is no room for it just before mix1_all. In w_unet, y0a ends at 14592+1024=15616 and wqkv starts at 19200; wc2 is used in conv.second, earlier, and pdown is loaded after project.

~~~diff
--- a/src/mamba/plan.py
+++ b/src/mamba/plan.py
@@ -9,7 +9,7 @@
     *[(f"xf{n}", "late", 2560 + 1536 * n, (128, 2, 384), BF) for n in range(5)],
     *[(f"mgall{n}", "late", 6144 * (n % 2), (128, 8, 384), BF) for n in range(3)],
     ("xg", "act", 0, (128, 12, 384), BF),
-    ("sel5", "act", 9216, (26, 5, 128), BF),
+    ("sel5", "w_unet", 15616, (26, 5, 128), BF),
     ("act5", "act", 10752, (128, 5, 384), BF),
     ("gate", "act", 14592, (128, 3, 384), BF),
     ("rbc", "act", 16896, (128, 384), F32),
~~~

The read of mix1_all should no longer find bytes of sel5, as the 1280 bytes from w_unet 15616 to 16896 touch neither y0a nor wqkv. The kernel likely passes; the moved loads remain the least read part.

~~~text
tile_stack_unet_mamba780_pythia1b.py: 33 modules, 1479 lines
Relative error of output 0 in the simulator: 3.061e-03
Relative error of output 1 in the simulator: 4.607e-03
Relative error of output 2 in the simulator: 5.397e-03
1 passed
~~~

The fix was run again with one part left out at a time (lines of the changed kernel):
- src/mamba/plan.py:12: needed; without it: E   concourse.bass_interp.WorkerFailure: Worker process crashed during simulation: 1 (exit code 1), 3 (exit code 1), 4 (exit code 1), 7 (exit code 1), 8 (exit code 1)
- src/unet/intake.py:38: needed; without it: E   concourse.bass_interp.WorkerRaceCondition: Worker process crashed during simulation: 1 (exit code 1), 2 (exit code 1), 3 (exit code 1), 4 (exit code 1), 5 (exit code 1), 6 (exit code 1), 7 (exit c

## Why

In unet_intake the copy at src/common/groupnorm.py:16 reads bank 6 and raises k.dve to 7, while the Tensor engine waited in scale_and_bias for k.dve 3 and 6 and then ran warm, which writes bank 6. The first run raised PsumBankConflict on that pair. The second run showed a separate fault: m_in.prepare fills sel5, at act 9216 to 10496, before proj.output reads mix1_all, which starts at 10240. With both patches the check passed; leaving out either made it fail.

The first try slipped in leaving sel5 in place: its last 256 bytes lay on mix1_all.

In these runs warm in unet_intake failed after a wait for k.dve 6 and held after 7, and sel5 failed when filled over mix1_all before that read and held at w_unet 15616.

Read before the verdict: src/common/groupnorm.py:1-45, src/unet/intake.py:1-45, src/common/kit.py:1-45, src/common/arena.py:1-50, src/unet/conv.py:1-75, src/common/stream.py:1-20, docs/trainium-docs/memories/02-psum.md:183-215, src/unet/plan.py:1-55.
